# Will this change to a Trainium2 kernel pass its check?

The kernel runs 4 model parts in a row (lintf, samvit, mingru, tinystar) on the 8 cores of one Trainium2 chip. It is written with Tile and Bass and kept as a source tree under src/, which a build step joins into one file. The check builds it, runs it in the instruction-level simulator with the race detector on, and compares the outputs with a reference. The source before the change passes.

## The change

~~~diff
--- a/src/common/gelu.py
+++ b/src/common/gelu.py
@@ -1,7 +1,8 @@
 from src.common.isa import FN
 PER_BANK = 4
-def up_gelu(p, hid, xT, w, cols, bias, ring, ready, landed, per_bank=PER_BANK):
+def up_gelu(p, hid, xT, w, cols, bias, ring, ready, landed, per_bank=PER_BANK, units=None):
     tiles, rows, deep = hid.shape[1], hid.shape[2], xT.shape[1]
+    units = units or [slice(j * 128, j * 128 + 128) for j in range(tiles)]
     marks = []
     for g in range(0, tiles, per_bank):
         bank = p.bank[ring[(g // per_bank) % len(ring)]]
@@ -10,7 +11,7 @@
             for k in range(deep):
                 lane = p.pe.after(ready, landed[g // per_bank], bank.free)
                 last = j == mine[-1] and k == deep - 1
-                m = (lane if last else lane.quiet).matmul(bank.ap[:, (j - g) * rows : (j - g + 1) * rows], w[:, k, j * 128 : j * 128 + 128], xT[:, k, :], start=k == 0, stop=k == deep - 1)
+                m = (lane if last else lane.quiet).matmul(bank.ap[:, (j - g) * rows : (j - g + 1) * rows], w[:, k, units[j]], xT[:, k, :], start=k == 0, stop=k == deep - 1)
         for j in mine:
             marks.append(p.act.after(m).activation(hid[:, j, :], bank.ap[:, (j - g) * rows : (j - g + 1) * rows], FN.Gelu_apprx_tanh, bias=cols[:, bias + j : bias + j + 1]))
         bank.free = marks[-1]
--- a/src/common/vectors.py
+++ b/src/common/vectors.py
@@ -5,6 +5,8 @@
 SIX = [every(6, k) for k in range(6)]
 JOINED = FOUR + [every(2, k, 512) for k in range(2)]
 REPEATED = FOUR + [every(2, k) for k in range(2)]
+def hidden(tiles):
+    return [every(tiles, k) for k in range(tiles)]
 def tiled(src, joined=False):
     if joined:
         return [src[0:512, :].rearrange("(p k) n -> p k n", k=4), src[512:768, :].rearrange("(p k) n -> p k n", k=2)]
@@ -15,6 +17,8 @@
     return src.rearrange("(k p) n -> p k n", p=128)
 def wide_loads(vectors, stack):
     return [(stack[i : i + 1, : v.shape[0]], v.rearrange("(a n) -> a n", a=1)) for i, v in enumerate(vectors)]
+def column_load(vector, columns):
+    return columns, vector.rearrange("(p k) -> p k", p=128)
 def tall_loads(vectors, stack):
     loads, at = [], 0
     for v in vectors:
--- a/src/lintf/loads.py
+++ b/src/lintf/loads.py
@@ -1,5 +1,5 @@
 from src.common.stream import Batch
-from src.common.vectors import pieces, tall_loads, tiled, wide_loads
+from src.common.vectors import column_load, pieces, tiled, wide_loads
 from src.lintf import config as C
 def batches(p):
     i, t = (lambda n: p.ins["lintf_" + n]), p.t
@@ -15,10 +15,9 @@
         w("wq", "w_q"),
         w("wo", "w_o"),
     ]
-    up, down = tiled(i("w_mup")), i("w_mdown").rearrange("(k p) n -> p k n", p=128)
-    ups = [Batch(f"l.up{c}", pieces(t("l.up")[:, :, 512 * c : 512 * c + 512], up[:, :, 512 * c : 512 * c + 512], 0, 4)) for c in range(2)]
-    vec = wide_loads([i(n) for n in C.WIDE_M], t("l.wide_m")) + tall_loads([i("b_mup")], t("l.tall"))
-    out += [Batch("l.vec", vec), Batch("l.rows2", rows[3:]), *ups]
-    out += [Batch(f"l.down{c}", pieces(t("l.down"), down, 4 * c, 4 * c + 4)) for c in range(2)]
+    vec = wide_loads([i(n) for n in C.WIDE_M], t("l.wide_m")) + [column_load(i("b_mup"), t("l.bup"))]
+    out += [Batch("l.vec", vec), Batch("l.rows2", rows[3:])]
+    out += [Batch("l.up", pieces(t("l.up"), tiled(i("w_mup")), 0, 4, 2))]
+    out += [Batch(f"l.down{c}", pieces(t("l.down"), tiled(i("w_mdown")), 4 * c, 4 * c + 4, 4)) for c in range(2)]
     return out
 
--- a/src/lintf/mix.py
+++ b/src/lintf/mix.py
@@ -16,8 +16,8 @@
     return elu1(p, t("l.qT").rearrange("p j r -> p (j r)"), bank, t("l.low"), t("l.exp"), m, k)
 def residual(p):
     t = p.t
-    parts = [(t("l.wide_m"), FOUR), (t("l.tall"), [slice(0, 128)])]
-    columns(p, t("l.cols")[:, 8:24], parts, 0, p.stream.mark("l.vec"), p.act)
+    columns(p, t("l.cols")[:, C.NORM_M : C.BIAS_UP], [(t("l.wide_m"), FOUR)], 0, p.stream.mark("l.vec"), p.act)
+    p.act.copy(t("l.cols")[:, C.BIAS_UP : C.BIAS_UP + 8], t("l.bup"))
     bias = bias_row(p, t("l.rows"), C.ROW_O, ALL, 128)
     return chain(p, p.bank[RESIDUAL].ap, [(t("ident"), t("l.x")), bias], [p.bank[RESIDUAL].free, p.stream.mark("l.rows2")], part="first")
 def summed(p, states):
--- a/src/lintf/mlp.py
+++ b/src/lintf/mlp.py
@@ -5,7 +5,7 @@
 from src.common.mm import bias_row, chain
 from src.common.norm import centred, statistics
 from src.common.turn import bf16, scaled, turn
-from src.common.vectors import FOUR
+from src.common.vectors import FOUR, hidden
 from src.common.warm import spin
 from src.lintf import config as C
 from src.lintf.mix import ALL, RESIDUAL
@@ -31,9 +31,9 @@
     return marks
 def product(p, slot, there):
     t, part = p.t, p.bank[PARTS[slot]]
-    landed = [p.stream.mark(f"l.up{c}") for c in range(2)]
+    landed = [p.stream.mark("l.up")] * 2
     xT = t("l.h2s")[:, slot, :].rearrange("p (k r) -> p k r", k=4)
-    hid = up_gelu(p, t("l.hid")[:, slot, :, :], xT, t("l.up"), t("l.cols"), C.BIAS_UP, (0, 1), there, landed)
+    hid = up_gelu(p, t("l.hid")[:, slot, :, :], xT, t("l.up"), t("l.cols"), C.BIAS_UP, (0, 1), there, landed, units=hidden(8))
     steps = [(t("l.hid")[:, slot, j, :], t("l.down")[:, j, :], hid[j], p.stream.mark(f"l.down{j // 4}")) for j in range(8)]
     return chain(p, part.ap, steps, part.free)
 def stage(p, x1, gap, behind):
--- a/src/lintf/plan.py
+++ b/src/lintf/plan.py
@@ -5,7 +5,7 @@
     *pack("const", 1024, (A, M), [
         ("l.wide_a", (2, 512), BF16),
         ("l.wide_m", (2, 512), BF16),
-        ("l.tall", (8, 128), BF16),
+        ("l.bup", (128, 8), BF16),
         ("l.cols", (128, 24), F32),
         ("l.rows", (5, 512), BF16),
     ]),
--- a/src/samvit/attend.py
+++ b/src/samvit/attend.py
@@ -13,7 +13,8 @@
     p.empty = p.pool.after(m).memset(p.t("s.hank")[64:128, :, :], 0.0)
 def ahead(p):
     parts = [(p.t("s.wide"), JOINED), (p.t("s.wide"), SIX), (p.t("s.tall"), [slice(0, 128)])]
-    columns(p, p.t("s.cols"), parts, 1, p.stream.mark("s.vec"), p.act)
+    columns(p, p.t("s.cols")[:, 0 : C.BIAS_UP], parts, 1, p.stream.mark("s.vec"), p.act)
+    p.act.copy(p.t("s.cols")[:, C.BIAS_UP : C.BIAS_UP + 12], p.t("s.bup"))
 def prepare(p):
     t = p.t
     p.dve.after(p.stream.mark("s.rows")).tensor_scalar(t("s.half")[:2, :], t("s.rows")[:2, :], 0.5, None, ALU.mult)
--- a/src/samvit/config.py
+++ b/src/samvit/config.py
@@ -4,7 +4,7 @@
 TILES_A, TILES_M = 0, 24
 BIAS_Q, BIAS_K, BIAS_UP = 48, 51, 54
 ROW_O, ROW_DOWN, ROW_V = range(3)
-WIDE, TALL = ("g_a", "b_a", "g_m", "b_m"), ("b_q", "b_k", "b_up")
+WIDE, TALL = ("g_a", "b_a", "g_m", "b_m"), ("b_q", "b_k")
 ROWS = ("b_o", "b_down", "b_v")
 CHUNKS = (slice(0, 512), slice(0, 256))
 COLS = (slice(0, 512), slice(512, 768))
--- a/src/samvit/loads.py
+++ b/src/samvit/loads.py
@@ -1,19 +1,18 @@
 from concourse import bass
 from src.common.stream import Batch
-from src.common.vectors import pieces, plain, tall_loads, tiled, wide_loads
+from src.common.vectors import column_load, pieces, tall_loads, tiled, wide_loads
 from src.samvit import config as C
 def batches(p, core):
     i, t = (lambda n: p.ins["samvit_" + n]), p.t
     half = core // 4
     halves = i("w_o").rearrange("(a k p) n -> a p k n", a=2, p=128)
     pick = lambda a: halves[bass.ds(a, 1), :, :, :].rearrange("a p k n -> (a p) k n")
-    up, down = tiled(i("w_up")), plain(i("w_down"))
+    up, down = tiled(i("w_up")), tiled(i("w_down"))
     w = lambda name, src: Batch("s." + name, list(zip((t("s." + name)[:, 0:4, :], t("s." + name)[:, 4:6, :]), tiled(i(src), joined=True))))
     small = [
-        Batch("s.vec", wide_loads([i(n) for n in C.WIDE], t("s.wide")) + tall_loads([i(n) for n in C.TALL], t("s.tall"))),
+        Batch("s.vec", wide_loads([i(n) for n in C.WIDE], t("s.wide")) + tall_loads([i(n) for n in C.TALL], t("s.tall")) + [column_load(i("b_up"), t("s.bup"))]),
         Batch("s.rows", wide_loads([i(n) for n in C.ROWS], t("s.rows"))),
     ]
-    block = lambda c: pieces(t("s.up")[:, :, 512 * c : 512 * c + 512], up[:, :, 512 * c : 512 * c + 512], 0, 6, 2)
     return small, [
         Batch("s.hank", [(t("s.hank")[0:32, :, :], bass.AP(i("pos_bias").tensor, 384, [[1, 32], [1023, 6], [1, 224]]))]),
         w("wq", "w_q"),
@@ -21,7 +20,7 @@
         w("wv", "w_v"),
         Batch("s.own", pieces(t("s.own"), pick(half), 0, 3)),
         Batch("s.far", pieces(t("s.far"), pick(1 - half), 0, 3)),
-        *[Batch(f"s.up{c}", block(c)) for c in range(3)],
+        *[Batch(f"s.up{c}", pieces(t("s.up"), up, 2 * c, 2 * c + 2)) for c in range(3)],
         *[Batch(f"s.down{c}", pieces(t("s.down"), down, 4 * c, 4 * c + 4, 2)) for c in range(3)],
     ]
 
--- a/src/samvit/mlp.py
+++ b/src/samvit/mlp.py
@@ -4,7 +4,7 @@
 from src.common.mm import bias_row, chain
 from src.common.norm import centred_halves, roots, statistics
 from src.common.turn import bf16, scaled, turn
-from src.common.vectors import SIX
+from src.common.vectors import SIX, hidden
 from src.common.warm import spin
 from src.samvit import config as C
 RESIDUAL, PARTIAL = 1, 2
@@ -49,7 +49,7 @@
     spin(p, 4, 3)
     h2, xh = norm(p, x1)
     gap()
-    hid = up_gelu(p, t("s.hid"), t("s.h2T"), t("s.up"), t("s.cols"), C.BIAS_UP, (0, 1, 6, 7), h2, [p.stream.mark(f"s.up{c}") for c in range(3)])
+    hid = up_gelu(p, t("s.hid"), t("s.h2T"), t("s.up"), t("s.cols"), C.BIAS_UP, (0, 1, 6, 7), h2, [p.stream.mark("s.up0", "s.up1", "s.up2")] * 3, units=hidden(12))
     roots(p)
     sent = []
     for c, out in enumerate(halves(p, PARTIAL)):
--- a/src/samvit/plan.py
+++ b/src/samvit/plan.py
@@ -4,8 +4,9 @@
 PLAN = [
     *pack("const", 7360, (FIRST, M), [
         ("s.wide", (4, 768), BF16),
-        ("s.tall", (18, 128), BF16),
+        ("s.tall", (6, 128), BF16),
         ("s.cols", (128, 66), F32),
+        ("s.bup", (128, 12), BF16),
         ("s.rows", (3, 768), BF16),
         ("s.half", (3, 768), BF16),
     ]),
--- a/src/schedule.py
+++ b/src/schedule.py
@@ -56,7 +56,7 @@
             parts = l_mlp.stage(p, l_mix.stage(p, k, states), lambda: s_attend.ahead(p), lambda: s_attend.prepare(p))
             norm.roots(p)
             rows, ready = l_mlp.send(p, 0, side, parts[0])
-            p.stream.through("s.up1", after=rows.here)
+            p.stream.through("s.up2", after=rows.here)
             late = lambda: rest.append(l_mlp.send(p, 1, side, parts[1])[1])
             rest = []
             qk, v = s_attend.stage(p, l_mlp.output(p, 0, ready), late)
~~~

## Review

The diff loads the down weights of both MLPs in another row layout, cuts the loads of the up weights by contraction tiles and takes their columns in strides, replaces l.tall and twelve rows of s.tall by column tiles, and lets one through step run on to s.up2. How do every, tiled, plain, pieces and tall_loads in src/common/vectors.py address the rows of a weight or vector?

~~~text
$ cat -n src/common/vectors.py | sed -n '1,38p'
1	from src.common.isa import BF16
2	def every(step, k, start=0):
3	    return slice(start + k, start + 128 * step, step)
4	FOUR = [every(4, k) for k in range(4)]
5	SIX = [every(6, k) for k in range(6)]
6	JOINED = FOUR + [every(2, k, 512) for k in range(2)]
7	REPEATED = FOUR + [every(2, k) for k in range(2)]
8	def tiled(src, joined=False):
9	    if joined:
10	        return [src[0:512, :].rearrange("(p k) n -> p k n", k=4), src[512:768, :].rearrange("(p k) n -> p k n", k=2)]
11	    return src.rearrange("(p k) n -> p k n", p=128)
12	def pieces(tile, src, first, last, step=1):
13	    return [(tile[:, k : k + step, :], src[:, k : k + step, :]) for k in range(first, last, step)]
14	def plain(src):
15	    return src.rearrange("(k p) n -> p k n", p=128)
16	def wide_loads(vectors, stack):
17	    return [(stack[i : i + 1, : v.shape[0]], v.rearrange("(a n) -> a n", a=1)) for i, v in enumerate(vectors)]
18	def tall_loads(vectors, stack):
19	    loads, at = [], 0
20	    for v in vectors:
21	        n = v.shape[0] // 128
22	        loads.append((stack[at : at + n, :], v.rearrange("(a n) -> a n", n=128)))
23	        at += n
24	    assert at == stack.shape[0]
25	    return loads
26	def columns(p, cols, parts, bank, ready, lane):
27	    dst = p.bank[bank].ap.bitcast(BF16)
28	    at, todo = 0, [(stack, s) for stack, slices in parts for s in slices]
29	    for i, (stack, s) in enumerate(todo):
30	        rows = stack.shape[0]
31	        step = rows + rows % 2
32	        lane_ = p.pe.after(ready, p.ident_ready, p.bank[bank].free)
33	        m = (lane_ if i == len(todo) - 1 else lane_.quiet).transpose(dst[:, at : at + rows], stack[:, s], p.t("ident")[:rows, :rows])
34	        at += step
35	    src = dst[:, 0:at]
36	    out = lane.after(m).copy(cols[:, 0:at], src) if lane is p.act else lane.after(m).tensor_copy(cols[:, 0:at], src)
37	    p.bank[bank].free = out
38	    return out
~~~

The loads files import Batch from src/common/stream.py. How are batches issued, on which queues, what do mark and through wait for, and does mark accept several names?

~~~text
$ cat -n src/common/stream.py | sed -n '1,63p'
1	from src.common.isa import F32
2	from src.common.lanes import Mark
3	RING = 32
4	IN_FLIGHT = 4_000_000
5	class Batch:
6	    def __init__(self, name, loads, queue="sync"):
7	        self.name, self.loads, self.queue = name, loads, queue
8	class Stream:
9	    def __init__(self, program):
10	        self.nc = program.nc
11	        self.ring = [program.tc.alloc_semaphore(f"load{i}") for i in range(RING)]
12	        self.order, self.issued, self.parked = [], 0, {}
13	        self.begin()
14	    def begin(self):
15	        self.count, self.live, self.done, self.flying = [0] * RING, {}, [], []
16	    def add(self, batches):
17	        self.order += batches
18	    def through(self, name, after=None):
19	        self.hold(after)
20	        while True:
21	            batch = self.order.pop(0)
22	            self.issue(batch)
23	            if batch.name == name:
24	                return
25	    def park(self, batches):
26	        self.parked |= {b.name: b for b in batches}
27	    def unpark(self, *names):
28	        for name in names:
29	            self.issue(self.parked.pop(name))
30	    def hold(self, mark):
31	        if mark is not None:
32	            self.nc.sync.wait_ge(mark.sem, mark.count)
33	    def issue(self, batch):
34	        self.live[batch.name] = self.load(batch.loads, getattr(self.nc, batch.queue))
35	    def load(self, loads, engine):
36	        slot = self.issued % RING
37	        self.issued += 1
38	        if self.count[slot]:
39	            engine.wait_ge(self.ring[slot], self.count[slot])
40	        self.count[slot] += 16 * len(loads)
41	        mark = Mark(self.ring[slot], self.count[slot])
42	        if engine is self.nc.sync:
43	            self.make_room(sum(size_of(dst) for dst, _ in loads), mark)
44	        for dst, src in loads:
45	            engine.dma_start(out=dst, in_=src).then_inc(self.ring[slot], 16)
46	        self.done += [(mark, dst) for dst, _ in loads]
47	        return mark
48	    def make_room(self, size, mark):
49	        while self.flying and sum(n for n, _ in self.flying) + size > IN_FLIGHT:
50	            _, oldest = self.flying.pop(0)
51	            self.nc.sync.wait_ge(oldest.sem, oldest.count)
52	        self.flying.append((size, mark))
53	    def mark(self, *names):
54	        return [self.live.get(n) for n in names]
55	    def finish(self, done):
56	        for mark, ap in self.done:
57	            t = ap.tensor
58	            done.setdefault((mark.sem, mark.count), []).append(t[tuple(slice(None) for _ in t.shape)])
59	def size_of(ap):
60	    n = 4 if ap.dtype == F32 else 2
61	    for k in ap.shape:
62	        n *= k
63	    return n
~~~

The diff changes a through in src/schedule.py from s.up1 to s.up2. In which order do the stages and the through steps run?

~~~text
$ cat -n src/schedule.py | sed -n '1,80p'
1	from contextlib import ExitStack
2	from src.common import consts, exchange, norm, outputs, slots, warm
3	from src.common.isa import ALU, FN
4	from src.common.program import Program
5	from src.lintf import attend as l_attend
6	from src.lintf import loads as l_loads
7	from src.lintf import mix as l_mix
8	from src.lintf import mlp as l_mlp
9	from src.lintf import plan as l_plan
10	from src.mingru import config as m_config
11	from src.mingru import loads as m_loads
12	from src.mingru import mlp as m_mlp
13	from src.mingru import plan as m_plan
14	from src.mingru import scan as m_scan
15	from src.mingru import windows as m_windows
16	from src.samvit import attend as s_attend
17	from src.samvit import loads as s_loads
18	from src.samvit import mlp as s_mlp
19	from src.samvit import plan as s_plan
20	from src.samvit import scores as s_scores
21	from src.tinystar import attend as t_attend
22	from src.tinystar import keys as t_keys
23	from src.tinystar import loads as t_loads
24	from src.tinystar import mlp as t_mlp
25	from src.tinystar import plan as t_plan
26	from src.tinystar import query as t_query
27	from src.tinystar import total as t_total
28	PLAN = [*consts.PLAN, *slots.PLAN, *l_plan.PLAN, *s_plan.PLAN, *m_plan.PLAN, *t_plan.PLAN]
29	def fill(p, core):
30	    s_small, s_weights = s_loads.batches(p, core)
31	    m_small, gates, m_wo, m_mlp_weights = m_loads.batches(p)
32	    t_small, keys, values, t_first, t_late = t_loads.batches(p, core)
33	    for small in (s_small, m_small, t_small):
34	        p.stream.park(small)
35	    for batches in (s_weights, gates, keys, m_wo, m_mlp_weights, t_first, values, t_late):
36	        p.stream.add(batches)
37	def run(tc, ins, outs):
38	    with ExitStack() as stack, tc.manual_schedule():
39	        p = Program(tc, ins, outs, PLAN, stack)
40	        t, nc = p.t, p.nc
41	        p.stream.add(l_loads.batches(p))
42	        side = nc.vector.snap(nc.vector.partition_id() // 4)
43	        p.gathered = slots.gathered(p)
44	        with p.section("stack"):
45	            p.stream.through("l.rows2")
46	            core = nc.sync.partition_id()
47	            fill(p, core)
48	            norm.roots(p)
49	            consts.make(p)
50	            nc.gpsimd.remote_dma_hostgen_rebase()
51	            k, mine = l_attend.stage(p)
52	            states = exchange.gather(p, "states", t("l.states"), t("l.mine").rearrange("p j f -> p (j f)"), mine)
53	            s_attend.empty(p)
54	            p.stream.unpark("s.vec", "s.rows")
55	            p.stream.through("l.down1", after=states.here)
56	            parts = l_mlp.stage(p, l_mix.stage(p, k, states), lambda: s_attend.ahead(p), lambda: s_attend.prepare(p))
57	            norm.roots(p)
58	            rows, ready = l_mlp.send(p, 0, side, parts[0])
59	            p.stream.through("s.up1", after=rows.here)
60	            late = lambda: rest.append(l_mlp.send(p, 1, side, parts[1])[1])
61	            rest = []
62	            qk, v = s_attend.stage(p, l_mlp.output(p, 0, ready), late)
63	            folds = m_windows.prepare(p)
64	            mT = s_scores.stage(p, qk, v)
65	            (heads,) = exchange.swap(p, ("heads", t("s.other"), t("s.mT").rearrange("p j r -> p (j r)"), mT))
66	            p.stream.through("t.kn", after=heads.here)
67	            s_mlp.early(p, mT)
68	            own = lambda rank: t("l.y")[:, 1 - rank // 4, :]
69	            other_work = lambda: exchange.to_first(p, "y0", [(slots.by_rank(p.gathered["y0"]), own)], l_mlp.output(p, 1, rest))
70	            halves, tails = s_mlp.stage(p, heads, other_work)
71	            p.stream.through("m.wo", after=halves.here)
72	            ready = m_windows.ahead(p)
73	            doubled = t_keys.double(p)
74	            t_keys.turn(p, range(0, 5), (6, 7, 4, 5), doubled)
75	            piece = m_windows.stage(p, folds, ready, halves.there)
76	            p.act.engine.preload_act_table(FN.Silu)
77	            pieces = exchange.gather(p, "pieces", t("m.pieces"), t("m.piece").rearrange("p k r -> p (k r)"), piece)
78	            p.stream.through("m.up", after=pieces.here)
79	            y1 = m_windows.rows(p, tails.there)
80	            t_query.ahead(p)
~~~

The diff replaces l.tall by l.bup in src/lintf/plan.py. Which offsets and lifetimes do the tiles of lintf have?

~~~text
$ cat -n src/lintf/plan.py | sed -n '1,42p'
1	from src.common.arena import pack
2	from src.common.isa import BF16, F32
3	A, M, SAMVIT = "l_attend", "l_mlp", "s_mlp"
4	PLAN = [
5	    *pack("const", 1024, (A, M), [
6	        ("l.wide_a", (2, 512), BF16),
7	        ("l.wide_m", (2, 512), BF16),
8	        ("l.tall", (8, 128), BF16),
9	        ("l.cols", (128, 24), F32),
10	        ("l.rows", (5, 512), BF16),
11	    ]),
12	    *pack("w1", 0, (A, M), [
13	        ("l.wk", (128, 4, 512), BF16),
14	        ("l.wv", (128, 4, 512), BF16),
15	        ("l.wq", (128, 4, 512), BF16),
16	        ("l.wo", (128, 4, 512), BF16),
17	        ("l.up", (128, 4, 1024), BF16),
18	        ("l.down", (128, 8, 512), BF16),
19	    ]),
20	    *pack("w1", 32768, (M, SAMVIT), [
21	        ("l.q", (128, 2, 512), BF16),
22	        ("l.y", (128, 2, 512), BF16),
23	    ]),
24	    *pack("w1", 36864, (A, M), [("l.x1z", (128, 2, 512), F32)]),
25	    *pack("act", 0, (A, M), [
26	        ("l.x", (128, 512), BF16),
27	        ("l.xn", (128, 512), BF16),
28	        ("l.hT", (128, 4, 128), BF16),
29	        ("l.low", (128, 512), F32),
30	        ("l.exp", (128, 512), F32),
31	        ("l.k", (128, 512), BF16),
32	        ("l.v", (128, 8, 65), BF16),
33	        ("l.mine", (128, 4, 65), BF16),
34	        ("l.state", (128, 4, 65), BF16),
35	        ("l.qT", (128, 4, 128), BF16),
36	        ("l.den", (128, 2, 4, 1), F32),
37	        ("l.mix", (128, 8, 64), BF16),
38	        ("l.mT", (128, 4, 128), BF16),
39	        ("l.h2T", (128, 4, 128), BF16),
40	        ("l.hid", (128, 2, 8, 128), BF16),
41	    ]),
42	]
~~~

src/lintf/plan.py lines 5 to 11 and the diff of src/samvit/plan.py put the changed tiles in region const from 1024 and 7360, so hazard one is bytes shared there. How does pack in src/common/arena.py align, and which check guards overlap?

~~~text
$ cat -n src/common/arena.py | sed -n '1,51p'
1	from concourse import mybir
2	from src.common.isa import BF16, F32
3	STAGES = ("l_attend", "l_mlp", "s_attend", "s_mlp", "m_scan", "m_gates", "m_mlp", "t_attend", "t_mlp", "t_sum")
4	SIZES = {
5	    "const": 19968,
6	    "w1": 49152,
7	    "w2": 61440,
8	    "w3": 11264,
9	    "w4": 27648,
10	    "recv": 17664,
11	    "act": 22528,
12	}
13	START = {}
14	for _name, _size in SIZES.items():
15	    START[_name] = sum(SIZES[k] for k in START)
16	TOTAL = sum(SIZES.values())
17	WIDTH = {BF16: 2, F32: 4}
18	def pack(region, start, span, items):
19	    out, at = [], start
20	    for name, shape, dtype in items:
21	        free = WIDTH[dtype]
22	        for n in shape[1:]:
23	            free *= n
24	        out.append((name, START[region] + at, free, shape, dtype, (STAGES.index(span[0]), STAGES.index(span[1]))))
25	        at += (free + 31) // 32 * 32
26	    assert at <= SIZES[region], f"{region}: {at} bytes packed, {SIZES[region]} in the region"
27	    return out
28	def check(plan):
29	    assert len({p[0] for p in plan}) == len(plan), "two tensors of one name"
30	    for i, (a, at, n, _, _, span) in enumerate(plan):
31	        for b, bt, m, _, _, other in plan[:i]:
32	            if at < bt + m and bt < at + n and span[0] <= other[1] and other[0] <= span[1]:
33	                raise AssertionError(f"{a} and {b} share bytes in one stage")
34	class Arena:
35	    def __init__(self, tc, plan, stack):
36	        check(plan)
37	        nc = self.nc = tc.nc
38	        base = (nc.sbuf_base + 63) // 64 * 64
39	        pad = base - nc.sbuf_base
40	        stack.enter_context(nc.sbuf_tensor("arena", [128, TOTAL + pad], mybir.dt.uint8))
41	        self.plan = {p[0]: p for p in plan}
42	        self.base, self.placed = base, {}
43	        self.pairs = [stack.enter_context(nc.psum_tensor(f"pair{i}", [128, 2, 512], F32)) for i in range(4)]
44	    def ap(self, name):
45	        if name not in self.placed:
46	            _, at, _, shape, dtype, _ = self.plan[name]
47	            self.placed[name] = self.nc.alloc_sbuf_tensor_at(name, list(shape), dtype, offset=self.base + at)
48	        t = self.placed[name]
49	        return t[tuple(slice(None) for _ in shape_of(t))]
50	def shape_of(t):
51	    return t.shape
~~~

src/common/stream.py line 54 shows that mark returns a list with live.get, which gives nothing for a batch not yet issued. How does after in src/common/lanes.py treat nested lists and missing marks, and which operations increment?

~~~text
$ cat -n src/common/lanes.py | sed -n '1,38p'
1	EPOCH = [0]
2	class Mark:
3	    def __init__(self, sem, count):
4	        self.sem, self.count, self.epoch = sem, count, EPOCH[0]
5	class Quiet:
6	    def __init__(self, lane):
7	        self.lane = lane
8	    def __getattr__(self, op):
9	        return lambda *args, **how: self.lane.issue(op, False, args, how)
10	class Lane:
11	    def __init__(self, name, engine, sem):
12	        self.name, self.engine, self.sem = name, engine, sem
13	        self.quiet = Quiet(self)
14	        self.begin()
15	    def begin(self):
16	        self.count, self.covered, self.seen, self.touched = 0, True, {}, {}
17	    def after(self, *marks):
18	        for m in marks:
19	            if isinstance(m, (list, tuple)):
20	                self.after(*m)
21	            elif m is not None and m.epoch == EPOCH[0] and self.seen.get(id(m.sem), 0) < m.count:
22	                self.engine.wait_ge(m.sem, m.count)
23	                self.seen[id(m.sem)] = m.count
24	        return self
25	    def issue(self, op, marked, args, how):
26	        for a in (*args, *how.values()):
27	            tensor = getattr(a, "tensor", None)
28	            if tensor is not None and tensor.name not in self.touched:
29	                self.touched[tensor.name] = a
30	        inst = getattr(self.engine, op)(*args, **how)
31	        self.covered = marked
32	        if not marked:
33	            return None
34	        inst.then_inc(self.sem, 1)
35	        self.count += 1
36	        return Mark(self.sem, self.count)
37	    def __getattr__(self, op):
38	        return lambda *args, **how: self.issue(op, True, args, how)
~~~

src/schedule.py lines 54 to 56 issue s.vec and l.down1 before l_mlp.stage. What do residual and the stages of src/lintf/mix.py read and write, and on which engines, around the new copy?

~~~text
$ cat -n src/lintf/mix.py | sed -n '1,58p'
1	from src.common.elu import elu1
2	from src.common.isa import ALU
3	from src.common.mm import bias_col, bias_row, chain, cols_by, rows_by
4	from src.common.turn import bf16, turn
5	from src.common.vectors import FOUR, columns
6	from src.common.warm import spin
7	from src.lintf import config as C
8	ALL = slice(0, 512)
9	RESIDUAL = 7
10	def queries(p, k):
11	    t, bank = p.t, p.bank[5]
12	    for j in range(4):
13	        s = slice(j * 128, j * 128 + 128)
14	        steps = cols_by(t("l.hT"), t("l.wq"), s) + [bias_col(p, t("l.rows"), C.ROW_Q, s, 128)]
15	        m = chain(p, bank.ap[:, s], steps, p.stream.mark("l.wq"))
16	    return elu1(p, t("l.qT").rearrange("p j r -> p (j r)"), bank, t("l.low"), t("l.exp"), m, k)
17	def residual(p):
18	    t = p.t
19	    parts = [(t("l.wide_m"), FOUR), (t("l.tall"), [slice(0, 128)])]
20	    columns(p, t("l.cols")[:, 8:24], parts, 0, p.stream.mark("l.vec"), p.act)
21	    bias = bias_row(p, t("l.rows"), C.ROW_O, ALL, 128)
22	    return chain(p, p.bank[RESIDUAL].ap, [(t("ident"), t("l.x")), bias], [p.bank[RESIDUAL].free, p.stream.mark("l.rows2")], part="first")
23	def summed(p, states):
24	    t, bank = p.t, p.bank[6]
25	    out = bank.ap[:, 0:260]
26	    m = chain(p, out, [(t("ident"), t("l.states")[:, s, :]) for s in range(8)], [states.there, bank.free])
27	    bank.free = p.act.after(m).copy(t("l.state").rearrange("p j f -> p (j f)"), out)
28	    return bank.free
29	def ratio(p, q, state):
30	    t, pair = p.t, p.pairs[0]
31	    for par in range(2):
32	        lo, out = par * 64, pair[:, par, 0:260].rearrange("p (j f) -> p j f", j=4)
33	        for j in range(4):
34	            lane = p.pe.after(q, state, p.bank[par].free)
35	            m = (lane if j == 3 else lane.quiet).matmul(out[:, j, :], t("l.qT")[lo : lo + 64, j, :], t("l.state")[lo : lo + 64, j, :], start=True, stop=True)
36	    spin(p, 4, 3)
37	    both = pair[:, :, 0:260].rearrange("p a (j f) -> p a j f", j=4)
38	    den = t("l.den")
39	    d = p.dve.after(m).tensor_scalar(den, both[:, :, :, 64:65], C.FLOOR, None, ALU.add)
40	    d = p.dve.after(d).reciprocal(den, den)
41	    mixed = t("l.mix").rearrange("p (j a) f -> p a j f", a=2)
42	    d = p.dve.after(d).tensor_tensor(mixed, both[:, :, :, 0:64], den.to_broadcast([128, 2, 4, 64]), ALU.mult)
43	    p.bank[0].free = p.bank[1].free = d
44	    low, high = turn(p, t("l.mix").rearrange("p h f -> p (h f)"), (2, 3), (FOUR[0:2], FOUR[2:4]), d)
45	    src = lambda b: bf16(p.bank[b])[:, 0:256].rearrange("p (k r) -> p k r", k=2)
46	    a = p.dve.after(low).tensor_copy(t("l.mT")[:, 0:2, :], src(2))
47	    b = p.act.after(high).copy(t("l.mT")[:, 2:4, :], src(3))
48	    p.bank[2].free, p.bank[3].free = a, b
49	    return [a, b]
50	def stage(p, k, states):
51	    q = queries(p, k)
52	    residual(p)
53	    spin(p, 4, 5)
54	    state = summed(p, states)
55	    spin(p, 4, 1)
56	    mT = ratio(p, q, state)
57	    spin(p, 4, 1)
58	    return chain(p, p.bank[RESIDUAL].ap, rows_by(p.t("l.mT"), p.t("l.wo"), ALL), [mT, p.stream.mark("l.wo")], part="next")
~~~

The diff changes product in src/lintf/mlp.py to strided hidden units. In which order does that file call ahead, product and the norm, and which lanes read l.cols?

~~~text
$ cat -n src/lintf/mlp.py | sed -n '1,60p'
1	from concourse import bass
2	from src.common import exchange
3	from src.common.gelu import up_gelu
4	from src.common.isa import ALU, FN
5	from src.common.mm import bias_row, chain
6	from src.common.norm import centred, statistics
7	from src.common.turn import bf16, scaled, turn
8	from src.common.vectors import FOUR
9	from src.common.warm import spin
10	from src.lintf import config as C
11	from src.lintf.mix import ALL, RESIDUAL
12	PARTS = (4, 3)
13	def norm(p, x1, gap):
14	    t, cols, bank = p.t, p.t("l.cols"), p.bank[RESIDUAL]
15	    root = statistics(p, bank.ap, [ALL], t("stat"), t("mean"), t("root")[:, 0:1], C.EPS, x1)
16	    p.act.engine.preload_act_table(FN.Gelu_apprx_tanh)
17	    gap()
18	    spin(p, 2, 2, after=p.steps[0])
19	    spin(p, 2, 2, after=p.steps[1])
20	    xn = centred(p, t("l.xn"), bank.ap, t("mean"), t("root")[:, 0:1], root)
21	    bank.free = xn
22	    low, high = turn(p, t("l.xn"), (4, 5), (FOUR[0:2], FOUR[2:4]), xn)
23	    marks = []
24	    for lane, b, turned, first in ((p.dve, 4, low, 0), (p.act, 5, high, 2)):
25	        for n in range(2):
26	            k = first + n
27	            m = scaled(p, lane, t("l.h2T")[:, k, :], bf16(p.bank[b])[:, n * 128 : n * 128 + 128],
28	                       C.column(cols, C.NORM_M, k, C.GAIN), C.column(cols, C.NORM_M, k, C.BIAS), turned)
29	        p.bank[b].free = m
30	        marks.append(m)
31	    return marks
32	def product(p, slot, there):
33	    t, part = p.t, p.bank[PARTS[slot]]
34	    landed = [p.stream.mark(f"l.up{c}") for c in range(2)]
35	    xT = t("l.h2s")[:, slot, :].rearrange("p (k r) -> p k r", k=4)
36	    hid = up_gelu(p, t("l.hid")[:, slot, :, :], xT, t("l.up"), t("l.cols"), C.BIAS_UP, (0, 1), there, landed)
37	    steps = [(t("l.hid")[:, slot, j, :], t("l.down")[:, j, :], hid[j], p.stream.mark(f"l.down{j // 4}")) for j in range(8)]
38	    return chain(p, part.ap, steps, part.free)
39	def stage(p, x1, gap, behind):
40	    t, bank = p.t, p.bank[RESIDUAL]
41	    spin(p, 2, 2)
42	    h2 = norm(p, x1, gap)
43	    there, here = exchange.share(p, "h2", [t("l.h2s")[:, k, :] for k in range(2)], t("l.h2T").rearrange("p k r -> p (k r)"), h2)
44	    p.stream.through("s.wq", after=here)
45	    m = chain(p, bank.ap, [bias_row(p, t("l.rows"), C.ROW_DOWN, ALL, 128)], bank.free, part="next")
46	    bank.free = p.residual = p.act.after(m).copy(t("l.x1z")[:, 0, :], bank.ap)
47	    behind()
48	    spin(p, 2, 5)
49	    spin(p, 2, 2, after=p.residual)
50	    return [product(p, slot, there[slot]) for slot in range(2)]
51	def send(p, slot, side, part):
52	    t, bank = p.t, p.bank[PARTS[slot]]
53	    own = 1 - side if slot == 0 else side
54	    residual = t("l.x1z")[:, bass.ds(own, 1), :].rearrange("p a n -> p (a n)")
55	    bank.free = p.dve.after(part, p.residual, p.empty).tensor_tensor(t("l.q")[:, slot, :], bank.ap, residual, ALU.add)
56	    (sent,) = exchange.swap(p, (f"q{slot}", t("l.qfar")[:, slot, :], t("l.q")[:, slot, :], bank.free))
57	    return sent, [sent.there, bank.free]
58	def output(p, slot, ready):
59	    t, s = p.t, slice(slot, slot + 1)
60	    return p.dve.after(ready).tensor_tensor(t("l.y")[:, s, :], t("l.q")[:, s, :], t("l.qfar")[:, s, :], ALU.add)
~~~

The diff changes ahead in src/samvit/attend.py so that the s.cols fill is split in two. Which operations of that file read s.cols, and with which waits?

~~~text
$ cat -n src/samvit/attend.py | sed -n '1,59p'
1	from src.common.isa import ALU, FN
2	from src.common.mm import bias_row, chain, cols_by, rows_by
3	from src.common.norm import centred, roots, statistics
4	from src.common.turn import bf16, scaled, turn
5	from src.common.vectors import JOINED, REPEATED, SIX, columns
6	from src.common.warm import spin
7	from src.samvit import config as C
8	EVEN, ODD = 5, 6
9	Q_BANKS, K_BANKS = (2, 3, 7), (0, 1, 2)
10	def empty(p):
11	    m = p.pool.memset(p.t("l.x1z")[:, 1, :], 0.0)
12	    m = p.pool.after(m).memset(p.t("s.hank")[32:64, :, :], 0.0)
13	    p.empty = p.pool.after(m).memset(p.t("s.hank")[64:128, :, :], 0.0)
14	def ahead(p):
15	    parts = [(p.t("s.wide"), JOINED), (p.t("s.wide"), SIX), (p.t("s.tall"), [slice(0, 128)])]
16	    columns(p, p.t("s.cols"), parts, 1, p.stream.mark("s.vec"), p.act)
17	def prepare(p):
18	    t = p.t
19	    p.dve.after(p.stream.mark("s.rows")).tensor_scalar(t("s.half")[:2, :], t("s.rows")[:2, :], 0.5, None, ALU.mult)
20	def position_bias(p, par, ready):
21	    t, bank = p.t, p.bank[(EVEN, ODD)[par]]
22	    steps = [(t("flip")[:, c : c + 128], t("s.hank")[:, par::2, c : c + 128]) for c in range(0, 128, 32)]
23	    chain(p, bank.ap[:, 0:384], steps, [ready, bank.free, p.empty, p.stream.mark("s.hank")], part="first")
24	def norm(p, rows):
25	    t, cols = p.t, p.t("s.cols")
26	    x = t("l.y")[:, 0:1, :]
27	    root = statistics(p, x, [(slice(None), c) for c in C.CHUNKS], t("stat"), t("mean"), t("root")[:, 0:1], C.EPS, rows)
28	    xn = centred(p, t("s.xn")[:, 0:512].rearrange("p (a f) -> p a f", a=1), x, t("mean"), t("root")[:, 0:1], root)
29	    position_bias(p, 1, rows)
30	    spin(p, 2, 1, after=p.steps[0])
31	    turned = turn(p, t("s.xn")[:, 0:512], (1, 0), (REPEATED[4:6], REPEATED[0:4]), xn)[::-1]
32	    marks = []
33	    for lane, bank, tiles in ((p.dve, 0, range(0, 4)), (p.act, 1, range(4, 6))):
34	        for n, i in enumerate(tiles):
35	            m = scaled(p, lane, t("s.hT")[:, i, :], bf16(p.bank[bank])[:, n * 128 : n * 128 + 128],
36	                       C.column(cols, C.TILES_A, i, C.GAIN_A), C.column(cols, C.TILES_A, i, C.BIAS_A), turned[bank])
37	        p.bank[bank].free = m
38	        marks.append(m)
39	    position_bias(p, 0, turned)
40	    return marks
41	def project(p, hT):
42	    t, cols = p.t, p.t("s.cols")
43	    vb = p.bank[4]
44	    for j in range(3):
45	        s = slice(j * 128, j * 128 + 128)
46	        qb, kb = p.bank[Q_BANKS[j]], p.bank[K_BANKS[j]]
47	        q = chain(p, qb.ap[:, 0:128], cols_by(t("s.hT"), t("s.wq"), s), [hT, p.stream.mark("s.wq"), qb.free])
48	        q = p.dve.after(q).tensor_scalar(t("s.qT")[:, j, :], qb.ap[:, 0:128], cols[:, C.BIAS_Q + j : C.BIAS_Q + j + 1], C.SCALE, ALU.add, ALU.mult)
49	        k = chain(p, kb.ap[:, 0:128], cols_by(t("s.hT"), t("s.wk"), s), [p.stream.mark("s.wk"), kb.free])
50	        k = p.act.after(k).activation(t("s.kT")[:, j, :], kb.ap[:, 0:128], FN.Identity, bias=cols[:, C.BIAS_K + j : C.BIAS_K + j + 1])
51	        qb.free, kb.free = q, k
52	    v = chain(p, vb.ap[:, 0:384], rows_by(t("s.hT"), t("s.wv"), slice(0, 384)) + [bias_row(p, t("s.rows"), C.ROW_V, slice(0, 384), 128)], [p.stream.mark("s.wv", "s.rows"), vb.free])
53	    v = p.dve.after(v).tensor_copy(t("s.v"), vb.ap[:, 0:384].rearrange("p (h f) -> p h f", h=6))
54	    vb.free = v
55	    return [q, k], v
56	def stage(p, rows, gap):
57	    hT = norm(p, rows)
58	    gap()
59	    return project(p, hT)
~~~

The diff passes all three up marks to up_gelu in src/samvit/mlp.py. How does that file use s.hid, s.down, s.h2T and the banks, and when are the down marks read?

~~~text
$ cat -n src/samvit/mlp.py | sed -n '1,61p'
1	from src.common import exchange
2	from src.common.gelu import up_gelu
3	from src.common.isa import ALU, FN
4	from src.common.mm import bias_row, chain
5	from src.common.norm import centred_halves, roots, statistics
6	from src.common.turn import bf16, scaled, turn
7	from src.common.vectors import SIX
8	from src.common.warm import spin
9	from src.samvit import config as C
10	RESIDUAL, PARTIAL = 1, 2
11	def halves(p, pair):
12	    return [p.pairs[pair][:, 0, :], p.pairs[pair][:, 1, 0:256]]
13	def early(p, mT):
14	    t, x = p.t, p.t("l.y")[:, 0, :]
15	    for c, out in enumerate(halves(p, RESIDUAL)):
16	        cols = C.COLS[c]
17	        steps = [(t("ident"), x[:, C.CHUNKS[c]]), bias_row(p, t("s.rows"), C.ROW_O, cols, 128)]
18	        steps += [(t("s.mT")[:, k, :], t("s.own")[:, k, cols], mT) for k in range(3)]
19	        chain(p, out, steps, [p.bank[2].free, p.bank[3].free, p.stream.mark("s.own")], part="first")
20	def projected(p, heads):
21	    t = p.t
22	    other = t("s.other").rearrange("p (k r) -> p k r", k=3)
23	    return [chain(p, out, [(other[:, k, :], t("s.far")[:, k, C.COLS[c]]) for k in range(3)], [heads.there, p.stream.mark("s.far")], part="next") for c, out in enumerate(halves(p, RESIDUAL))]
24	def norm(p, x1):
25	    t, cols = p.t, p.t("s.cols")
26	    row = p.pairs[RESIDUAL][:, :, :].rearrange("p a f -> p (a f)")[:, 0:768]
27	    root, shift, negated = (t("root")[:, i : i + 1] for i in range(3))
28	    m = statistics(p, row, C.COLS, t("stat"), t("mean"), root, C.EPS, x1, negated)
29	    xn = centred_halves(p, t("s.xn"), p.pairs[RESIDUAL][:, :, :], t("mean"), root, negated, shift, m)
30	    spin(p, 4, 2, after=p.steps[0])
31	    spin(p, 4, 2, after=p.steps[1])
32	    turned = turn(p, t("s.xn"), (6, 0), (SIX[4:6], SIX[0:4]), xn)
33	    marks = []
34	    for lane, bank, m0, tiles in ((p.dve, 0, turned[1], range(0, 4)), (p.act, 6, turned[0], range(4, 6))):
35	        for n, k in enumerate(tiles):
36	            m = scaled(p, lane, t("s.h2T")[:, k, :], bf16(p.bank[bank])[:, n * 128 : n * 128 + 128],
37	                       C.column(cols, C.TILES_M, k, C.GAIN_M), C.column(cols, C.TILES_M, k, C.BIAS_M), m0)
38	        p.bank[bank].free = m
39	        marks.append(m)
40	    spin(p, 4, 4, after=turned[1])
41	    xh = p.act.after(xn).activation(t("s.xh"), row, FN.Copy, scale=0.5)
42	    p.act.engine.preload_act_table(FN.Gelu_apprx_tanh)
43	    p.bank[2 * RESIDUAL].free = p.bank[2 * RESIDUAL + 1].free = xh
44	    return marks, xh
45	def stage(p, heads, gap):
46	    t = p.t
47	    p.stream.unpark("m.vec", "t.vec")
48	    x1 = projected(p, heads)
49	    spin(p, 4, 3)
50	    h2, xh = norm(p, x1)
51	    gap()
52	    hid = up_gelu(p, t("s.hid"), t("s.h2T"), t("s.up"), t("s.cols"), C.BIAS_UP, (0, 1, 6, 7), h2, [p.stream.mark(f"s.up{c}") for c in range(3)])
53	    roots(p)
54	    sent = []
55	    for c, out in enumerate(halves(p, PARTIAL)):
56	        steps = [bias_row(p, t("s.half"), C.ROW_DOWN, C.COLS[c], 128)]
57	        steps += [(t("s.hid")[:, j, :], t("s.down")[:, j, C.COLS[c]], hid[j], p.stream.mark(f"s.down{j // 4}")) for j in range(12)]
58	        m = chain(p, out, steps, p.bank[4 + c].free)
59	        m = p.bank[4 + c].free = p.dve.after(m, xh).tensor_tensor(t("s.part")[:, C.COLS[c]], out, t("s.xh")[:, C.COLS[c]], ALU.add)
60	        sent.append(exchange.scatter(p, f"halves{c}", t(f"s.halves{c}"), t("s.part")[:, C.COLS[c]], m, "R (m S j) c -> S (R m j) c", m=4, j=4))
61	    return sent
~~~

src/common/arena.py lines 21 to 27 round to 32 bytes, so l.bup takes 32 bytes for 256, and l.cols moves from 3328 to 3104 and l.rows from 3424 to 3200 in const. Lane.after goes through nested lists. src/schedule.py line 28 joins the mingru plan to the same arena. Which mingru tiles now cover those bytes?

~~~text
$ cat -n src/mingru/plan.py | sed -n '1,47p'
1	from src.common.arena import pack
2	from src.common.isa import BF16, F32
3	FIRST, A, G, M, T = "l_attend", "m_scan", "m_gates", "m_mlp", "t_attend"
4	PLAN = [
5	    *pack("const", 1024, ("s_attend", M), [
6	        ("m.tall", (6, 128), BF16),
7	        ("m.wide", (1, 512), BF16),
8	        ("m.rows", (1, 512), BF16),
9	        ("m.cols", (128, 15), F32),
10	        ("m.fold", (128, 64), BF16),
11	        ("m.order", (64, 40), BF16),
12	    ]),
13	    *pack("w3", 0, (FIRST, M), [
14	        ("m.wy", (128, 4, 128), BF16),
15	        ("m.wu", (128, 4, 128), BF16),
16	        ("m.wf", (128, 4, 128), BF16),
17	        ("m.wo", (128, 8, 512), BF16),
18	    ]),
19	    *pack("w1", 0, ("m_scan", M), [
20	        ("m.gate", (128, 4, 768), BF16),
21	        ("m.up", (128, 4, 768), BF16),
22	        ("m.down", (128, 6, 512), BF16),
23	    ]),
24	    *pack("act", 0, (A, T), [("m.y1", (64, 768), BF16)]),
25	    *pack("act", 2048, (A, M), [
26	        ("m.xq", (128, 4, 40), BF16),
27	        ("m.sq", (128, 4, 40), BF16),
28	        ("m.xg", (128, 4, 40), F32),
29	        ("m.root", (128, 40), F32),
30	        ("m.piece", (128, 4, 40), BF16),
31	    ]),
32	    *pack("act", 5120, (A, M), [
33	        ("m.th", (128, 320), F32),
34	        ("m.keep", (128, 320), F32),
35	        ("m.feed", (128, 320), F32),
36	        ("m.trail", (128, 320), F32),
37	        ("m.side", (128, 320), F32),
38	        ("m.g", (128, 8, 40), BF16),
39	    ]),
40	    *pack("act", 12288, (A, T), [
41	        ("m.sg", (128, 6, 80), F32),
42	        ("m.hid", (128, 6, 80), BF16),
43	        ("m.pT", (128, 4, 40), BF16),
44	        ("m.yT", (128, 4, 40), BF16),
45	        ("m.y2", (40, 512), BF16),
46	    ]),
47	]
~~~

In const m.rows covers 2304 to 3328, so m.rows now meets l.cols at 3104 to 3200. src/samvit/mlp.py line 47 unparks m.vec ahead of the samvit MLP. Which tiles do the mingru batches load, so that early writers of const bytes can be listed?

~~~text
$ cat -n src/mingru/loads.py | sed -n '1,9p'
1	from src.common.stream import Batch
2	from src.common.vectors import pieces, plain, tall_loads, tiled, wide_loads
3	def batches(p):
4	    i, t = (lambda n: p.ins["mingru_" + n]), p.t
5	    w = lambda name, src: Batch("m." + name, [(t("m." + name), tiled(i(src)))])
6	    deep = lambda name, src, tiles: Batch("m." + name, pieces(t("m." + name), plain(i(src)), 0, tiles, 2))
7	    vec = tall_loads([i("b_u"), i("b_f"), i("g_m")], t("m.tall")) + wide_loads([i("g_a")], t("m.wide")) + wide_loads([i("b_o")], t("m.rows"))
8	    gates = [w("wf", "w_f"), w("wu", "w_u"), w("wy", "w_y")]
9	    return [Batch("m.vec", vec, "scalar")], gates, [deep("wo", "w_o", 8)], [deep("gate", "w_mgate", 4), deep("up", "w_mup", 4), deep("down", "w_mdown", 6)]
~~~

The hazards in view are the m.rows load over l.cols and l.rows, and the sync order of s.up2. The new copies of l.bup and s.bup into l.cols and s.cols stand on the ACT engine behind columns. Does the changed kernel pass?

## Verdict

1. Values: hidden unit j on partition p becomes 8p+j (lintf) or 12p+j (samvit). The up slices, column_load biases and tiled down rows agree. Six s.tall rows fill s.cols 48 to 54.
2. New ACT copies have no wait of their own. Before them columns makes ACT wait for a PE transpose that waited for l.vec or s.vec, which carry bup. Before the gelus, PE waits for later ACT marks: l.state (mix.py 27, 34) and p.residual (mlp.py 46, 49).
3. Const: l.cols moves to 3104-3200, l.rows to 3200-4224. m.rows (2304-3328) now meets l.bup and l.cols. Its scalar load (samvit/mlp.py 47) follows attention work that waits on PE behind product, whose chain waited on the hid marks.
4. Up blocks: gelu now needs all three s.up loads; schedule line 59 issues s.up2 behind rows.here, before heads.here, so its mark exists when the gelu is built.
5. Greatest risk: m.rows over l.cols, ordered as in 3. Likely passes.

Forecast: passes.

## The check

~~~text
tile_stack_lintf_samvit_mingru_tinystar.py: 46 modules, 1709 lines
Relative error of output 0 in the simulator: 3.418e-03
Relative error of output 1 in the simulator: 4.462e-03
Relative error of output 2 in the simulator: 5.450e-03
Relative error of output 3 in the simulator: 6.438e-03
1 passed
~~~

## What the pass rests on

The check passed the changed kernel, as answered, with four relative errors between 3.418e-03 and 6.438e-03; a pass does not show why. With s.up split by contraction tiles, each gelu bank reads all six tiles, so the triple mark in src/samvit/mlp.py carries much. Does the kernel fail when the first bank waits for s.up0 alone?

The wait of PE for s.up0, s.up1 and s.up2 before the first up_gelu bank guards every read of s.up, because the loads now split the contraction tiles (two each) and each bank multiplies all six. With the former list of one mark per bank, PE starts bank 0 after s.up0 alone and reads tiles 2 to 5, which the DMAs of s.up1 and s.up2 write. No earlier PE wait for those two loads was seen in the lines read, so nothing orders the reads: a data race, even if the bytes have landed in simulated time.

~~~diff
--- a/src/samvit/mlp.py
+++ b/src/samvit/mlp.py
@@ -49,7 +49,7 @@
     spin(p, 4, 3)
     h2, xh = norm(p, x1)
     gap()
-    hid = up_gelu(p, t("s.hid"), t("s.h2T"), t("s.up"), t("s.cols"), C.BIAS_UP, (0, 1, 6, 7), h2, [p.stream.mark("s.up0", "s.up1", "s.up2")] * 3, units=hidden(12))
+    hid = up_gelu(p, t("s.hid"), t("s.h2T"), t("s.up"), t("s.cols"), C.BIAS_UP, (0, 1, 6, 7), h2, [p.stream.mark(f"s.up{c}") for c in range(3)], units=hidden(12))
     roots(p)
     sent = []
     for c, out in enumerate(halves(p, PARTIAL)):
~~~

The build passes, and the run ends with a RaceCondition of the race detector between the matmul reads of s.up on PE in src/common/gelu.py and a DMA write of s.up by the batch s.up1 or s.up2.

~~~text
tile_stack_lintf_samvit_mingru_tinystar.py: 46 modules, 1709 lines
E   concourse.bass_interp.WorkerRaceCondition: Worker process crashed during simulation: 1 (exit code 1), 2 (exit code 1), 3 (exit code 1), 4 (exit code 1), 5 (exit code 1), 6 (exit code 1), 7 (exit code 1), 8 (exit code 1)
E   Worker 1 raised bass_rust.RaceCondition: Single-core race (core 0)
E   READ(timed_kernel/s.up_138) without proper synchronization with prior op WRITE(timed_kernel/s.up_138) that updates load22 to 16, but this READ only waited on load22 >= 0. The prior op is SDMA packets on HWDGE queue of SP (qSPDynamicHW) engines 0,1,2,3,4,5,6,7,8,9,10,11,12,13,14,15 (#39 on engine 0).
E   Prior Instruction I-1651 :  SP DMACopy wait:S[load16]>=32 out=[dt.bfloat16@timed_kernel/s.up_138_set+3072:[[9216, 128], [1, 1536]]] in=[dt.bfloat16@samvit_w_up_set+3072:[[9216, 128], [1, 1536]]] queue=qSPDynamicHW mode=Copy oob_is_err=True cce_op=AluOpType.bypass single_packet=False ant_dge_precooked=True  update:S[load22]+=16 layer=timed_kernel
E   Current Instruction I-3302 :  PE Matmult out=[dt.float32@pair0_set:[[1024, 128], [1, 128]]] in=[dt.bfloat16@timed_kernel/s.h2T_2713_set+256:[[768, 128], [1, 128]], dt.bfloat16@timed_kernel/s.up_138_set+3072:[[9216, 128], [12, 128]]] start_tensor_calc=False stop_tensor_calc=False tile_size=(128, 128) tile_position=(0, 0)  layer=timed_kernel
E   Prior WRITE AP: PhysicalAccessPattern(ap=[[9216, 128], [1, 1536]], offset=3072, dtype=dt.bfloat16, dynamic_ap_info=None, memref='timed_kernel/s.up_138', memsetref='timed_kernel/s.up_138_set', shape_register=None, bass_ap=None)
E   Current READ AP: PhysicalAccessPattern(ap=[[9216, 128], [12, 128]], offset=3072, dtype=dt.bfloat16, dynamic_ap_info=None, memref='timed_kernel/s.up_138', memsetref='timed_kernel/s.up_138_set', shape_register=None, bass_ap=None)
E   Shadow view of prior WRITE:386
E   Shadow view of current READ:643
E   Prior Instruction Traceback:
E     File "test_sim_stack_lintf_samvit_mingru_tinystar.py", line 1161, in test_tile_stack_lintf_samvit_mingru_tinystar
E       _rtest()
E     File "test_sim_stack_lintf_samvit_mingru_tinystar.py", line 867, in test_tile_stack_lintf_samvit_mingru_tinystar
E       _ret = tile_stack_lintf_samvit_mingru_tinystar_kernel(tc, ins, outs)
E     File "src/main.py:18, in tile_stack_lintf_samvit_mingru_tinystar_kernel
E       schedule__run(tc, ins, outs)
E     File "src/schedule.py:59, in schedule__run
E       p.stream.through("s.up2", after=rows.here)
E     File "src/common/stream.py:22, in through
E       self.issue(batch)
E     File "src/common/stream.py:34, in issue
E       self.live[batch.name] = self.load(batch.loads, getattr(self.nc, batch.queue))
E     File "src/common/stream.py:45, in load
E       engine.dma_start(out=dst, in_=src).then_inc(self.ring[slot], 16)
E   Current Instruction Traceback:
E     File "test_sim_stack_lintf_samvit_mingru_tinystar.py", line 1161, in test_tile_stack_lintf_samvit_mingru_tinystar
E       _rtest()
E     File "test_sim_stack_lintf_samvit_mingru_tinystar.py", line 867, in test_tile_stack_lintf_samvit_mingru_tinystar
E       _ret = tile_stack_lintf_samvit_mingru_tinystar_kernel(tc, ins, outs)
E     File "src/main.py:18, in tile_stack_lintf_samvit_mingru_tinystar_kernel
E       schedule__run(tc, ins, outs)
E     File "src/schedule.py:70, in schedule__run
E       halves, tails = samvit_mlp__stage(p, heads, other_work)
E     File "src/samvit/mlp.py:52, in samvit_mlp__stage
E       hid = common_gelu__up_gelu(p, t("s.hid"), t("s.h2T"), t("s.up"), t("s.cols"), samvit_config__BIAS_UP, (0, 1, 6, 7), h2, [p.stream.mark(f"s.up{c}") for c in range(3)], units=common_vectors__hidden(12))
E     File "src/common/gelu.py:14, in common_gelu__up_gelu
E       m = (lane if last else lane.quiet).matmul(bank.ap[:, (j - g) * rows : (j - g + 1) * rows], w[:, k, units[j]], xT[:, k, :], start=k == 0, stop=k == deep - 1)
E     File "src/common/lanes.py:9, in <lambda>
E       return lambda *args, **how: self.lane.issue(op, False, args, how)
E     File "src/common/lanes.py:30, in issue
E       inst = getattr(self.engine, op)(*args, **how)
E   caused by RuntimeError: in instruction I-3302: OpDebugInfo(OpDebugInfoData { op_name: None, tensorizer_id: None, filename: Some("tile_stack_lintf_samvit_mingru_tinystar.py"), lineno: Some(94), bass_funcname: Some("common_lanes__Lane.issue"), kernel_name: Some("test_tile_stack_lintf_samvit_mingru_tinystar:timed_kernel"), 
E   (The other workers' errors are in this exception's `raised`, and on stderr.)
1 failed
~~~

## Why

In src/samvit/loads.py the change cuts the s.up batches by contraction tile, two tiles per batch, while up_gelu in src/common/gelu.py multiplies all six in each bank. The changed src/samvit/mlp.py hands every bank the marks of s.up0, s.up1 and s.up2, and that version passed. With one mark per bank put back, the run ended in a RaceCondition: a PE Matmult read s.up from element 3072, tile 2, written by an SP DMA that updates load22 to 16, while the read had waited only for load22 >= 0. The runs do not isolate the copies of l.bup and s.bup or the moved const bytes. Here the samvit up product held where each bank's waits covered the loads of all the s.up bytes it read, and raced where bank 0 lacked the wait for tile 2.

Read before the verdict: src/common/vectors.py:1-38, src/common/stream.py:1-63, src/schedule.py:1-80, src/lintf/plan.py:1-42, src/common/arena.py:1-51, src/common/lanes.py:1-38, src/lintf/mix.py:1-58, src/lintf/mlp.py:1-60, src/samvit/attend.py:1-59, src/samvit/mlp.py:1-61, src/mingru/plan.py:1-47, src/mingru/loads.py:1-9.
